# Will this change to a Trainium2 kernel pass its check?

The kernel runs 3 model parts in a row (aimv2, helium, llama1b) on the 8 cores of one Trainium2 chip. It is written with Tile and Bass and kept as a source tree under src/, which a build step joins into one file. The check builds it, runs it in the instruction-level simulator with the race detector on, and compares the outputs with a reference. The source before the change passes.

## The change

~~~diff
--- a/src/aimv2/stages.py
+++ b/src/aimv2/stages.py
@@ -86,7 +86,6 @@
         for which in ("k", "v"):
             l_loads.side(nc, A, W, K.ins, which)
         l_loads.weights(nc, A, W, K.ins)
-        l_loads.cache(nc, A, W, K.ins, "V")
 def close(K):
     with K.section("aimv2_close") as (nc, A, L, W, R):
         for p in range(2):
--- a/src/llama1b/project.py
+++ b/src/llama1b/project.py
@@ -16,11 +16,10 @@
     ss = A.f32(other)[0:16, 0:1]
     n = L.pe.up(nc.tensor.matmul(ss, A["l_s16"][:, :], A["l_ones"][:, :], start=True, stop=True))
     L.pe.hold(nc.scalar, n)
-    norms.root(nc, A, L, ss, A["l_rs"][:, :], 2048, config.EPS)
+    n = norms.root(nc, A, L, ss, A["l_rs"][:, :], 2048, config.EPS)
     R.free(other, L.act)
-    bank = R.keep(R.take(nc.tensor))
-    L.pe.up(pe.group(nc, A.f32(bank)[0:16, 0:384], ((A["l_h"][:, j, :], A["l_w"][:, j, :]) for j in range(16))))
+    bank = R.take(nc.tensor)
+    q = L.pe.up(pe.group(nc, A.f32(bank)[0:16, 0:384], ((A["l_h"][:, j, :], A["l_w"][:, j, :]) for j in range(16))))
     L.ends(A, pe="l_h l_w l_s16 l_ones", act="l_rs eps")
-    L.pe.last(A.banks[bank])
-    return bank
+    return bank, q, n
 
--- a/src/llama1b/rope.py
+++ b/src/llama1b/rope.py
@@ -1,7 +1,9 @@
 from concourse import mybir
 from src.common import consts, evac
 ALU = mybir.AluOpType
-def turn(nc, A, L, R, bank):
+def turn(nc, A, L, R, bank, q, rs):
+    L.pe.hold(nc.vector, q)
+    L.act.hold(nc.vector, rs)
     psum, a, b = A.f32(bank)[0:16, :], A["l_a"], A["l_b"]
     x = psum[:, 0:320].rearrange("p (h c e) -> p h c e", h=5, c=2)
     def table(name, c):
--- a/src/llama1b/stages.py
+++ b/src/llama1b/stages.py
@@ -25,13 +25,11 @@
         projections.gain(nc, A, L)
         L.dve.hold(nc.sync, 1)
         W.depth = 12
+        loads.cache(nc, A, W, K.ins, "V")
         loads.output(nc, A, W, K.ins)
 def project(K):
     with K.section("llama1b_project") as (nc, A, L, W, R):
-        K.held = projections.run(nc, A, L, R)
-def turn(K):
-    with K.section("llama1b_rope") as (nc, A, L, W, R):
-        rope.turn(nc, A, L, R, K.held)
+        rope.turn(nc, A, L, R, *projections.run(nc, A, L, R))
 def place(K):
     with K.section("llama1b_place") as (nc, A, L, W, R):
         rope.place(nc, A, L, R, 0)
--- a/src/schedule.py
+++ b/src/schedule.py
@@ -34,28 +34,28 @@
         aimv2.result(K, 0)
         aimv2.result(K, 1)
         llama.keys(K, range(8))
-        K.warm(4)
+        K.warm(3)
         helium.project(K, 1)
         llama.merge(K)
         llama.gain(K)
         helium.turn(K, 1)
         llama.project(K)
+        K.warm(2)
+        llama.place(K)
         for i in (1, 2):
             helium.scores(K, i)
+        llama.scores(K)
         helium.divide(K, 1)
         helium.turn_weights(K, 1)
+        llama.exponents(K)
         helium.divide(K, 2)
+        llama.pairs(K, "V", (0,))
+        llama.divide(K)
         helium.mix(K, 1)
         helium.turn_weights(K, 2)
-        helium.mix(K, 2)
-        llama.turn(K)
-        llama.place(K)
-        llama.scores(K)
-        llama.exponents(K)
-        llama.pairs(K, "V", (0,))
-        llama.divide(K)
         llama.turn_weights(K)
         llama.pairs(K, "V", (1,))
+        helium.mix(K, 2)
         llama.mix(K)
         helium.output(K, 0)
         store(K, outs[0][:, :].rearrange("(i p) n -> p i n", p=128), K.A["a_y0A"][:, :, :])
~~~

## Review

The change moves the llama1b V cache load, merges rope into the project section, drops R.keep and reorders the schedule. In which order do the stages run before the change, and what stands around llama.project and llama.turn?

~~~text
$ cat -n src/schedule.py | sed -n '1,74p'
1	from src.aimv2 import config as a_config
2	from src.aimv2 import stages as aimv2
3	from src.common import consts, kit
4	from src.helium import config as h_config
5	from src.helium import stages as helium
6	from src.llama1b import config as l_config
7	from src.llama1b import stages as llama
8	def run(tc, ins, outs):
9	    K = kit.Kit(tc, ins, (consts.TENSORS, a_config.TENSORS, h_config.TENSORS, l_config.TENSORS))
10	    with K.exchanges():
11	        aimv2.attention(K)
12	        llama.constants(K)
13	        aimv2.output(K)
14	        aimv2.first_up(K)
15	        aimv2.down(K, 0, 0)
16	        aimv2.down(K, 0, 1)
17	        aimv2.second_up(K)
18	        aimv2.last_loads(K)
19	        aimv2.down(K, 1, 0)
20	        aimv2.down(K, 1, 1)
21	        K.warm(12)
22	        helium.project(K, 0)
23	        helium.turn(K, 0)
24	        helium.scores(K, 0)
25	        helium.divide(K, 0)
26	        aimv2.rows(K, 0)
27	        helium.turn_weights(K, 0)
28	        helium.mix(K, 0)
29	        aimv2.close(K)
30	        aimv2.rows(K, 1)
31	        llama.pairs(K, "K")
32	        helium.scout(K)
33	        helium.send(K, 0)
34	        aimv2.result(K, 0)
35	        aimv2.result(K, 1)
36	        llama.keys(K, range(8))
37	        K.warm(4)
38	        helium.project(K, 1)
39	        llama.merge(K)
40	        llama.gain(K)
41	        helium.turn(K, 1)
42	        llama.project(K)
43	        for i in (1, 2):
44	            helium.scores(K, i)
45	        helium.divide(K, 1)
46	        helium.turn_weights(K, 1)
47	        helium.divide(K, 2)
48	        helium.mix(K, 1)
49	        helium.turn_weights(K, 2)
50	        helium.mix(K, 2)
51	        llama.turn(K)
52	        llama.place(K)
53	        llama.scores(K)
54	        llama.exponents(K)
55	        llama.pairs(K, "V", (0,))
56	        llama.divide(K)
57	        llama.turn_weights(K)
58	        llama.pairs(K, "V", (1,))
59	        llama.mix(K)
60	        helium.output(K, 0)
61	        store(K, outs[0][:, :].rearrange("(i p) n -> p i n", p=128), K.A["a_y0A"][:, :, :])
62	        store_block(K, outs, 0)
63	        llama.output(K)
64	        helium.output(K, 1)
65	        helium.output(K, 2)
66	        store_block(K, outs, 1)
67	        llama.total(K)
68	        store_block(K, outs, 2)
69	        store(K, outs[2][:, :], K.A["l_y2"][:, :])
70	def store(K, out, src):
71	    with K.tc.If(K.pid == 0):
72	        K.nc.sync.dma_start(out=out, in_=src)
73	def store_block(K, outs, i):
74	    store(K, outs[1][i * 128:(i + 1) * 128, :], K.A[f"h_y1A{i}"][:, :, :].rearrange("p r n -> p (r n)"))
~~~

In src/schedule.py last_loads is at line 18 and llama.gain at line 40. What do the kit's sections, K.held and K.warm do?

~~~text
$ cat -n src/common/kit.py | sed -n '1,30p'
1	from contextlib import contextmanager
2	from concourse.mybir import EngineType as E
3	from src.common import arena, consts, exchange, lanes, pe, ring, stream
4	RECEIVED = ("a_mixS", "a_hmT0", "a_hmT1", "a_rp00", "a_rp01", "a_rp10", "a_rp11", "a_uT0", "a_uT1", "a_y0A", "h_x20", "h_x21", "h_scoutA", "h_x3A",
5	            "h_mixA0", "h_mixA1", "h_mixA2", "h_y1A0", "h_y1A1", "h_y1A2", "l_rp")
6	class Kit:
7	    def __init__(self, tc, ins, tables):
8	        self.tc, self.nc, self.ins = tc, tc.nc, ins
9	        self.A = arena.Arena(self.nc)
10	        self.A.plan(*tables)
11	        self.table = self.nc.inline_tensor(consts.table(), "consts")
12	        self.L = lanes.Lanes(tc, 12)
13	        self.W, self.R = stream.Stream(self.nc, self.A, self.L), ring.Ring(self.A, range(7))
14	        self.X, self.pid, self.held = None, None, None
15	    @contextmanager
16	    def exchanges(self):
17	        ordered = {E.PE, E.DVE, E.Pool, E.SP}
18	        self.nc.gpsimd.memset(self.A["l_rp"][:, :], 0.0)
19	        with self.tc.manual_schedule(engines=ordered), exchange.opened(self.tc, [self.A[n][:] for n in RECEIVED], 48) as self.X:
20	            yield
21	    def warm(self, count):
22	        with self.section("warm") as (nc, A, L, W, R):
23	            pe.warm(nc, A, L, count)
24	    @contextmanager
25	    def section(self, name):
26	        with self.L.section(name):
27	            self.W.open()
28	            self.R.open()
29	            self.A.ready.clear()
30	            yield self.nc, self.A, self.L, self.W, self.R
~~~

Lines 42 to 59 of src/schedule.py place llama.project and llama.turn nine stages apart, and the change joins them. How do the lane objects behind hold, up, last and ends count and wait?

~~~text
$ cat -n src/common/lanes.py | sed -n '1,35p'
1	from contextlib import contextmanager
2	class Lane:
3	    def __init__(self, home, name):
4	        self.home, self.sem, self.n, self.seen = home, home.tc.alloc_semaphore(name), 0, {}
5	    def up(self, ins, by=1):
6	        ins.then_inc(self.sem, by)
7	        self.n += by
8	        return self.n
9	    def hold(self, engine, n):
10	        if n > self.seen.get(engine.engine, 0):
11	            engine.wait_ge(self.sem, n)
12	            self.seen[engine.engine] = n
13	    def last(self, *tensors):
14	        self.home.done.setdefault((self.sem, self.n), []).extend(t[:] for t in tensors)
15	class Lanes:
16	    def __init__(self, tc, loads):
17	        self.tc, self.done = tc, None
18	        self.pe, self.act, self.dve, self.pool = (Lane(self, n) for n in ("pe", "act", "dve", "pool"))
19	        self.loads = [Lane(self, f"load{i}") for i in range(loads)]
20	    def ends(self, A, **names):
21	        for lane, text in names.items():
22	            if text:
23	                getattr(self, lane).last(*(A[name] for name in text.split()))
24	    @contextmanager
25	    def section(self, name):
26	        lanes = [self.pe, self.act, self.dve, self.pool, *self.loads]
27	        for lane in lanes:
28	            lane.n, lane.seen = 0, {}
29	        self.done = {}
30	        with self.tc.tile_critical(name=name, done=self.done):
31	            yield
32	            for lane in lanes:
33	                if lane.n:
34	                    self.done.setdefault((lane.sem, lane.n), [])
35	        self.done = None
~~~

The schedule shows the order of stages but not the bank handling. What do R.take, R.keep and R.free do, and what happens to a bank that is taken but not freed or kept?

~~~text
$ cat -n src/common/ring.py | sed -n '1,21p'
1	class Ring:
2	    def __init__(self, A, banks):
3	        self.A, self.banks, self.at, self.credit, self.kept = A, banks, 0, {}, set()
4	    def open(self):
5	        self.credit = {}
6	    def take(self, engine):
7	        while self.banks[self.at % len(self.banks)] in self.kept:
8	            self.at += 1
9	        bank = self.banks[self.at % len(self.banks)]
10	        self.at += 1
11	        if bank in self.credit:
12	            lane, n = self.credit.pop(bank)
13	            lane.hold(engine, n)
14	        return bank
15	    def keep(self, bank):
16	        self.kept.add(bank)
17	        return bank
18	    def free(self, bank, lane):
19	        self.kept.discard(bank)
20	        self.credit[bank] = (lane, lane.n)
21	        lane.last(self.A.banks[bank])
~~~

src/common/ring.py shows that keep reserves a bank until free, which also posts the credit. Lanes restart at zero per section. What does llama1b project.py do before the change, line by line?

~~~text
$ cat -n src/llama1b/project.py | sed -n '1,25p'
1	from concourse import mybir
2	from src.common import norms, pe
3	from src.llama1b import config
4	ALU = mybir.AluOpType
5	ACT = mybir.ActivationFunctionType
6	X = mybir.AxisListType.X
7	def gain(nc, A, L):
8	    x = A["h_x3A"][:, :, :, :].rearrange("q r n b -> q (r n) b")
9	    L.dve.up(nc.vector.tensor_tensor(out=A["l_h"][:, :, :], in0=x, in1=A["l_g"][:, :].unsqueeze(2).to_broadcast((128, 16, 16)), op=ALU.mult))
10	    s = L.act.up(nc.scalar.activation(out=A["l_sq"][:, :, :], in_=x, func=ACT.Square))
11	    L.act.hold(nc.vector, s)
12	    L.dve.up(nc.vector.tensor_reduce(out=A["l_s16"][:, :], in_=A["l_sq"][:, :, :].rearrange("p j b -> p b j"), axis=X, op=ALU.add))
13	    L.ends(A, act="h_x3A l_sq", dve="h_x3A l_h l_g l_sq l_s16")
14	def run(nc, A, L, R):
15	    other = R.take(nc.tensor)
16	    ss = A.f32(other)[0:16, 0:1]
17	    n = L.pe.up(nc.tensor.matmul(ss, A["l_s16"][:, :], A["l_ones"][:, :], start=True, stop=True))
18	    L.pe.hold(nc.scalar, n)
19	    norms.root(nc, A, L, ss, A["l_rs"][:, :], 2048, config.EPS)
20	    R.free(other, L.act)
21	    bank = R.keep(R.take(nc.tensor))
22	    L.pe.up(pe.group(nc, A.f32(bank)[0:16, 0:384], ((A["l_h"][:, j, :], A["l_w"][:, j, :]) for j in range(16))))
23	    L.ends(A, pe="l_h l_w l_s16 l_ones", act="l_rs eps")
24	    L.pe.last(A.banks[bank])
25	    return bank
~~~

The project file runs the norm and the projection in one section. The merged section now hands bank, q and the norm count to rope.turn. Which engines and lanes does rope.turn use, and where does it free the bank?

~~~text
$ cat -n src/llama1b/rope.py | sed -n '1,45p'
1	from concourse import mybir
2	from src.common import consts, evac
3	ALU = mybir.AluOpType
4	def turn(nc, A, L, R, bank):
5	    psum, a, b = A.f32(bank)[0:16, :], A["l_a"], A["l_b"]
6	    x = psum[:, 0:320].rearrange("p (h c e) -> p h c e", h=5, c=2)
7	    def table(name, c):
8	        return A[name][:, c, :].unsqueeze(1).to_broadcast((16, 5, 32))
9	    for c in range(2):
10	        L.dve.up(nc.vector.scalar_tensor_tensor(out=a[:, :, c, :], in0=x[:, :, c, :], scalar=A["l_rs"][:, :], in1=table("l_cos", c),
11	                                                op0=ALU.mult, op1=ALU.mult))
12	        n = L.dve.up(nc.vector.scalar_tensor_tensor(out=b[:, :, c, :], in0=x[:, :, 1 - c, :], scalar=A["l_rs"][:, :],
13	                                                    in1=table("l_sin", c), op0=ALU.mult, op1=ALU.mult))
14	    v = L.dve.up(nc.vector.tensor_scalar(out=A["l_v"][:, :], in0=psum[:, 320:384], scalar1=A["l_rs"][:, :], scalar2=None, op0=ALU.mult))
15	    R.free(bank, L.dve)
16	    L.dve.hold(nc.vector, n)
17	    n = L.dve.up(nc.vector.tensor_tensor(out=A["l_qk"][:, :, :], in0=a[:, :, :, :].rearrange("p h c e -> p h (c e)"),
18	                                         in1=b[:, :, :, :].rearrange("p h c e -> p h (c e)"), op=ALU.add))
19	    L.ends(A, dve="l_a l_b l_rs l_cos l_sin l_qk l_v")
20	def place(nc, A, L, R, at):
21	    one = consts.get(A, "ident", 16)[:, 0:16]
22	    L.dve.hold(nc.tensor, at)
23	    bank = R.take(nc.tensor)
24	    ps = A.f32(bank)[0:64, :]
25	    for g in range(5):
26	        last = nc.tensor.matmul(ps[:, g * 16:(g + 1) * 16], A["l_qk"][:, g, :], one, start=True, stop=True)
27	    n = L.pe.up(last)
28	    other = R.take(nc.tensor)
29	    vx = A.f32(other)[0:64, 0:64]
30	    v = L.pe.up(nc.tensor.matmul(vx, consts.get(A, "rep", 16), A["l_v"][:, :], start=True, stop=True))
31	    heads = ps[:, 0:64].rearrange("p (g b two) -> p b g two", g=4, two=2)
32	    L.pe.hold(nc.vector, n)
33	    for par in range(2):
34	        rows = slice(64 * par, 64 * par + 64)
35	        block = A["l_Q"][rows, :].rearrange("p (a b) -> p a b", b=72)[:, :, 4 * par:4 * par + 4]
36	        L.dve.up(nc.vector.tensor_copy(out=block, in_=heads[:, :, :, par]))
37	    for par in range(2):
38	        n = L.dve.up(nc.vector.tensor_copy(out=A["l_kn"][64 * par:64 * par + 64, :], in_=ps[:, 64 + par:80:2]))
39	    R.free(bank, L.dve)
40	    L.pe.hold(nc.scalar, v)
41	    evac.copy(nc, L, "act", A["l_vx"][:, :, :], vx.unsqueeze(1).to_broadcast((64, 2, 64)))
42	    R.free(other, L.act)
43	    L.pe.last(A["l_qk"], A["l_v"], A["consts"])
44	    L.act.last(A["l_vx"])
45	    L.dve.last(A["l_Q"], A["l_kn"])
~~~

The merged section calls norms.root and uses its return value as a count on the act lane. Does norms.root return a count at all, and on which lane?

~~~text
$ cat -n src/common/norms.py | sed -n '1,22p'
1	from concourse import mybir
2	ALU = mybir.AluOpType
3	ACT = mybir.ActivationFunctionType
4	TABLES = "natural_log_exp_and_others"
5	EPS = {1e-5: 0, 1e-6: 1}
6	def constants(nc, A, L):
7	    for value, c in EPS.items():
8	        L.pool.up(nc.gpsimd.memset(A["eps"][:, c:c + 1], value))
9	    L.pool.up(nc.gpsimd.memset(A["ones"][:, :], 1.0))
10	    L.pool.up(nc.gpsimd.memset(A["zeros"][:, :], 0.0))
11	    L.pool.last(A["eps"], A["ones"], A["zeros"])
12	    L.pool.hold(nc.scalar, L.pool.n)
13	    L.pool.hold(nc.tensor, L.pool.n)
14	def root(nc, A, L, sums, out, n, eps):
15	    rows = sums.shape[0]
16	    a = L.act.up(nc.scalar.activation(out=out, in_=sums, func=ACT.Ln, scale=1.0 / n, bias=A["eps"][0:rows, EPS[eps]:EPS[eps] + 1]))
17	    L.act.hold(nc.scalar, a)
18	    return L.act.up(nc.scalar.activation(out=out, in_=out, func=ACT.Exp, scale=-0.5))
19	def square_sum(nc, L, x, junk, out):
20	    return L.act.up(nc.scalar.activation(out=junk, in_=x, func=ACT.Square, accum_out=out))
21	def scale_rows(nc, L, out, x, factor):
22	    return L.dve.up(nc.vector.tensor_scalar(out=out, in0=x, scalar1=factor, scalar2=None, op0=ALU.mult))
~~~

norms.root returns the act count. The change moves loads.cache for V into llama.gain. Which sections in this file load the cache, and what depth does the stream use there?

~~~text
$ cat -n src/llama1b/stages.py | sed -n '1,59p'
1	from src.llama1b import cache, loads
2	from src.llama1b import mix as mixing
3	from src.llama1b import output as projection
4	from src.llama1b import project as projections
5	from src.llama1b import rope
6	from src.llama1b import scores as scoring
7	def constants(K):
8	    with K.section("llama1b_constants") as (nc, A, L, W, R):
9	        cache.constants(nc, A, L)
10	def pairs(K, which, halves=(0, 1)):
11	    with K.section("llama1b_pairs") as (nc, A, L, W, R):
12	        for c in halves:
13	            cache.pairs(nc, A, L, W, which, c)
14	def keys(K, which):
15	    with K.section("llama1b_keys") as (nc, A, L, W, R):
16	        for a in which:
17	            cache.turn(nc, A, L, R, a, "act", 0)
18	def merge(K):
19	    with K.section("llama1b_merge") as (nc, A, L, W, R):
20	        cache.angles(nc, A, L, W)
21	        for which in ("k", "v"):
22	            cache.merge(nc, A, L, W, which)
23	def gain(K):
24	    with K.section("llama1b_gain") as (nc, A, L, W, R):
25	        projections.gain(nc, A, L)
26	        L.dve.hold(nc.sync, 1)
27	        W.depth = 12
28	        loads.output(nc, A, W, K.ins)
29	def project(K):
30	    with K.section("llama1b_project") as (nc, A, L, W, R):
31	        K.held = projections.run(nc, A, L, R)
32	def turn(K):
33	    with K.section("llama1b_rope") as (nc, A, L, W, R):
34	        rope.turn(nc, A, L, R, K.held)
35	def place(K):
36	    with K.section("llama1b_place") as (nc, A, L, W, R):
37	        rope.place(nc, A, L, R, 0)
38	def scores(K):
39	    with K.section("llama1b_scores") as (nc, A, L, W, R):
40	        K.held = scoring.run(nc, A, L, R)
41	def exponents(K):
42	    with K.section("llama1b_exponents") as (nc, A, L, W, R):
43	        scoring.exponents(nc, A, L, R, *K.held)
44	def divide(K):
45	    with K.section("llama1b_divide") as (nc, A, L, W, R):
46	        scoring.divide(nc, A, L)
47	def turn_weights(K):
48	    with K.section("llama1b_turn") as (nc, A, L, W, R):
49	        mixing.turn(nc, A, L, R)
50	def mix(K):
51	    with K.section("llama1b_mix") as (nc, A, L, W, R):
52	        mixing.run(nc, A, L, R)
53	def output(K):
54	    with K.section("llama1b_output") as (nc, A, L, W, R):
55	        projection.parts(nc, A, L, R, 0)
56	    K.X.to_first(K.A["l_rp"][:, :], lambda r: [(K.A["l_rp"][16 * r:16 * r + 16, :], K.A["l_yp"][:, :])])
57	def total(K):
58	    with K.section("llama1b_total") as (nc, A, L, W, R):
59	        projection.total(nc, A, L, R, projection.residual(nc, A, L, R))
~~~

The moved load is issued through l_loads.cache. Which tensors does that function fill, and in how many pieces?

~~~text
$ cat -n src/llama1b/loads.py | sed -n '1,22p'
1	def small(nc, A, W, ins):
2	    W.load("l_g", ins["llama1b_g_a"][:].rearrange("(r q n) -> q r n", r=8, n=2), part=A["l_g"][:, :].rearrange("q (r n) -> q r n", n=2))
3	    for c, name in enumerate(("llama1b_cos", "llama1b_sin")):
4	        W.load("l_cs", ins[name][0:1, :].to_broadcast((16, 32)), part=A["l_cs"][:, c, :], key=("l_cs", c))
5	def cache(nc, A, W, ins, which):
6	    src = ins[f"llama1b_{which.lower()}_past"][:, 0, :, :].rearrange("b (p j) e -> p b j e", j=4)
7	    for c in range(4):
8	        part = slice(4 * c, 4 * c + 4)
9	        W.load("l_" + which, src[:, part, :, :], part=A["l_" + which][:, part, :, :], key=("l_" + which, c))
10	def weights(nc, A, W, ins):
11	    for n in range(2):
12	        for c in range(2):
13	            W.load("l_w", ins["llama1b_w_q"][:, :].rearrange("(r q n) m -> q n r m", r=8, n=2)[:, n, 4 * c:4 * c + 4, :],
14	                   part=A["l_w"][:, 8 * c + n:8 * c + 8:2, 0:256], key=("l_w", n, c))
15	def side(nc, A, W, ins, which):
16	    W.load("l_w" + which, ins["llama1b_w_" + which][:, :].rearrange("(r q n) m -> q r (n m)", r=8, n=2),
17	           part=A["l_w" + which][:, :, :].rearrange("q (r n) m -> q r (n m)", n=2))
18	def output(nc, A, W, ins):
19	    w = ins["llama1b_w_o"][:, :].rearrange("(a p) n -> p a n", p=128)
20	    for c in range(4):
21	        cols = slice(512 * c, 512 * c + 512)
22	        W.load("l_wo", w[:, :, cols], part=A["l_wo"][:, :, cols], key=("l_wo", c))
~~~

The loads run through the stream W, whose depth is set to 12 in gain. How does the stream pick a lane, wait for earlier loads and record completion?

~~~text
$ cat -n src/common/stream.py | sed -n '1,27p'
1	class Stream:
2	    def __init__(self, nc, A, lanes):
3	        self.nc, self.A, self.lanes = nc, A, lanes
4	        self.at, self.ticket, self.past, self.sent, self.depth = 0, {}, set(), [], len(lanes.loads)
5	    def open(self):
6	        self.past |= set(self.ticket)
7	        self.ticket, self.sent = {}, []
8	    def load(self, name, src, part=None, key=None, queue=None):
9	        engine = queue or self.nc.sync
10	        lane = self.lanes.loads[self.at % len(self.lanes.loads)]
11	        self.at += 1
12	        if lane.n:
13	            lane.hold(engine, lane.n)
14	        if len(self.sent) >= self.depth:
15	            before, n = self.sent[-self.depth]
16	            before.hold(engine, n)
17	        dst = self.A[name][:] if part is None else part
18	        lane.up(engine.dma_start(out=dst, in_=src), 16)
19	        self.sent.append((lane, lane.n))
20	        self.ticket[key or name] = (lane, lane.n)
21	        lane.last(self.A[name])
22	    def hold(self, engine, *keys):
23	        for key in keys:
24	            assert key in self.ticket or key in self.past, key
25	            if key in self.ticket:
26	                lane, n = self.ticket[key]
27	                lane.hold(engine, n)
~~~

Stream.load alternates 12 load lanes and posts each load on its tensor. The V halves of cache.pairs read l_V later. Which engine reads l_V, what does pairs write, and how does it wait?

~~~text
$ cat -n src/llama1b/cache.py | sed -n '1,34p'
1	from src.common import consts, evac, pe
2	def constants(nc, A, L):
3	    L.pool.up(nc.gpsimd.memset(A["l_Q"][:, :], 0.0))
4	    L.pool.up(nc.gpsimd.memset(A["l_ones"][:, :], 1.0))
5	    L.pool.last(A["l_Q"], A["l_ones"])
6	def angles(nc, A, L, W):
7	    W.hold(nc.gpsimd, ("l_cs", 0), ("l_cs", 1))
8	    for c in range(2):
9	        L.pool.up(nc.gpsimd.tensor_copy(out=A["l_cos"][:, c, :], in_=A["l_cs"][:, 0, :]))
10	        L.pool.up(nc.gpsimd.tensor_scalar_mul(A["l_sin"][:, c, :], A["l_cs"][:, 1, :], 1.0 if c else -1.0))
11	    L.pool.last(A["l_cs"], A["l_cos"], A["l_sin"])
12	def merge(nc, A, L, W, which):
13	    W.hold(nc.vector, "l_w" + which)
14	    at = 256 if which == "k" else 320
15	    L.dve.up(nc.vector.tensor_copy(out=A["l_w"][:, :, at:at + 64], in_=A["l_w" + which][:, :, :]))
16	    L.dve.last(A["l_w"], A["l_w" + which])
17	def pairs(nc, A, L, W, which, c):
18	    W.hold(nc.vector, ("l_" + which, 2 * c), ("l_" + which, 2 * c + 1))
19	    out = A["l_K2"][:, 4 * c:4 * c + 4, :, :, :] if which == "K" else A[f"l_V2{c}"][:, :, :, :, :]
20	    src = A["l_" + which][:, 8 * c:8 * c + 8, :, :].rearrange("p (a two) j e -> p a two j e", two=2)
21	    L.dve.up(nc.vector.tensor_copy(out=out.rearrange("p a j two e -> p a two j e"), in_=src))
22	    L.dve.last(A["l_" + which], A["l_K2" if which == "K" else f"l_V2{c}"])
23	def turn(nc, A, L, R, a, on, at):
24	    L.dve.hold(nc.tensor, at)
25	    bank = R.take(nc.tensor)
26	    out = A.f32(bank)
27	    n = L.pe.up(pe.turn(nc, [out[:, j * 128:(j + 1) * 128] for j in range(4)],
28	                        [A["l_K2"][:, a, j, :, :].rearrange("p two e -> p (two e)") for j in range(4)], consts.get(A, "ident")))
29	    lane = L.dve if on == "dve" else L.act
30	    L.pe.hold(nc.vector if on == "dve" else nc.scalar, n)
31	    evac.copy(nc, L, on, A["l_KT"][:, a, :], out)
32	    R.free(bank, lane)
33	    lane.last(A["l_KT"])
34	    L.pe.last(A["l_K2"], A["consts"])
~~~

The cache file shows pairs, angles and merge, with their engines. K.held is set by llama.scores and used by llama.exponents, with helium divide and turn_weights now between. Which banks does scoring.run hold for exponents, and are they kept?

~~~text
$ cat -n src/llama1b/scores.py | sed -n '1,34p'
1	from concourse import mybir
2	from src.common import consts, pe
3	from src.llama1b import config
4	ALU = mybir.AluOpType
5	ACT = mybir.ActivationFunctionType
6	X = mybir.AxisListType.X
7	def run(nc, A, L, R):
8	    new, old = R.keep(R.take(nc.tensor)), R.keep(R.take(nc.tensor))
9	    q = [A["l_Q"][:, a * 64:a * 64 + 64] for a in range(8)]
10	    pe.group(nc, A.f32(new)[0:64, 0:1], ((q[a], A["l_kn"][:, a:a + 1]) for a in range(8)))
11	    L.pe.up(pe.group(nc, A.f32(old)[0:64, :], ((q[a], A["l_KT"][:, a, :]) for a in range(8))))
12	    L.pe.last(A["l_Q"], A["l_kn"], A["l_KT"], A.banks[new], A.banks[old])
13	    return new, old
14	def exponents(nc, A, L, R, new, old):
15	    st, p, s, sn = A["l_stat"], A["l_p"], A.f32(old)[0:64, :], A.f32(new)[0:64, 0:1]
16	    L.dve.up(nc.vector.tensor_reduce(out=st[:, 0:1], in_=s, axis=X, op=ALU.max))
17	    L.dve.up(nc.vector.tensor_copy(out=st[:, 1:2], in_=sn))
18	    R.free(new, L.dve)
19	    L.dve.last(A.banks[old])
20	    L.dve.hold(nc.vector, L.dve.n)
21	    n = L.dve.up(nc.vector.tensor_scalar(out=st[:, 2:3], in0=st[:, 0:1], scalar1=st[:, 1:2], scalar2=-config.SCALE, op0=ALU.max, op1=ALU.mult))
22	    L.dve.hold(nc.scalar, n)
23	    L.act.up(nc.scalar.activation(out=p[:, :], in_=s, func=ACT.Exp, bias=st[:, 2:3], scale=config.SCALE, accum_out=st[:, 3:4]))
24	    R.free(old, L.act)
25	    L.act.up(nc.scalar.activation(out=st[:, 4:5], in_=st[:, 1:2], func=ACT.Exp, bias=st[:, 2:3], scale=config.SCALE))
26	    L.ends(A, act="l_p l_stat", dve="l_stat")
27	def divide(nc, A, L):
28	    st, p, one = A["l_stat"], A["l_p"], consts.get(A, "ident", 64)[:, 0:64]
29	    L.dve.hold(nc.vector, L.dve.up(nc.vector.tensor_tensor(out=st[:, 5:6], in0=st[:, 3:4], in1=st[:, 4:5], op=ALU.add)))
30	    L.dve.hold(nc.vector, L.dve.up(nc.vector.reciprocal(out=st[:, 6:7], in_=st[:, 5:6])))
31	    L.dve.up(nc.vector.tensor_scalar(out=p[:, :], in0=p[:, :], scalar1=st[:, 6:7], scalar2=None, op0=ALU.mult))
32	    L.dve.last(p)
33	    L.dve.up(nc.vector.tensor_scalar(out=A["l_dg"][:, :], in0=one, scalar1=st[:, 4:5], scalar2=st[:, 6:7], op0=ALU.mult, op1=ALU.mult))
34	    L.ends(A, dve="l_stat l_dg consts")
~~~

Does the changed kernel run through the check?

## Verdict

1. The change joins llama.project and rope.turn in one section, drops keep, moves the l_V loads into gain and reorders stages.
2. Lost section edge: rope's DVE reads of the bank and l_rs stood in a section of their own. Now rope holds DVE on pe 2 (the ss matmul is 1, the group is 2) and on act 2, which norms.root returns after Ln (1) and Exp (2). Both orders are covered.
3. Bank: rope frees it on dve at 5, after two passes of two operations and l_v; these follow the PE hold. Key dve 6 covers l_qk and l_v for place.
4. Scores keeps its banks until exponents; Ring.take skips them meanwhile.
5. l_V: the 6 loads of last_loads and 8 of gain fill lanes s to s+13, modulo 12, the same total of 14. Gain's eight lanes differ, and depth 12 blocks none. Each cache load is listed under l_V, so the later pairs section waits. In gain SP waits for dve 1, earlier on DVE than pairs: no cycle.
6. Lane counts start at zero in each section.
7. Open: ACT's order, left to Tile, was not traced. The kernel likely passes.

Forecast: passes.

## The check

~~~text
tile_stack_aimv2_helium_llama1b.py: 43 modules, 1438 lines
Relative error of output 0 in the simulator: 3.955e-03
Relative error of output 1 in the simulator: 6.541e-03
Relative error of output 2 in the simulator: 7.869e-03
1 passed
~~~

## What the pass rests on

The check printed 1 passed, with relative errors 3.955e-03, 6.541e-03 and 7.869e-03, so the changed kernel is sound there. The wait on pe for q replaced the section edge before rope's bank reads. What does the check report when that one wait is taken away?

In the merged project section, L.pe.hold(nc.vector, q) in src/llama1b/rope.py makes DVE wait for pe 2, the increment on the last matmul of the 16-matmul group that fills the bank. Tile adds no waits between instructions of one body, so the old section edge no longer orders this. Without the hold, DVE keeps the wait for act 2, which follows only the ss matmul at pe 1. The scalar_tensor_tensor reads of the bank and the group's writes are then unordered, which likely fails as a data race on PSUM.

~~~diff
--- a/src/llama1b/rope.py
+++ b/src/llama1b/rope.py
@@ -2,7 +2,6 @@
 from src.common import consts, evac
 ALU = mybir.AluOpType
 def turn(nc, A, L, R, bank, q, rs):
-    L.pe.hold(nc.vector, q)
     L.act.hold(nc.vector, rs)
     psum, a, b = A.f32(bank)[0:16, :], A["l_a"], A["l_b"]
     x = psum[:, 0:320].rearrange("p (h c e) -> p h c e", h=5, c=2)
~~~

Data race: the race detector likely reports a RaceCondition between a PE matmul of the group writing a PSUM bank and a DVE scalar_tensor_tensor in rope.turn reading it.

~~~text
tile_stack_aimv2_helium_llama1b.py: 43 modules, 1437 lines
E   concourse.bass_interp.WorkerRaceCondition: Worker process crashed during simulation: 2 (exit code 1), 3 (exit code 1), 4 (exit code 1), 5 (exit code 1), 6 (exit code 1)
E   Worker 2 raised bass_rust.PsumBankConflict: PSUM bank conflict (core 1): DVE READ(bank6) and the earlier PE WRITE(bank6) both use PSUM bank 6, partitions 0-31, and nothing orders them: the earlier instruction is PE instruction #718 and engine DVE is only synchronized with PE instructions through #704. Two engines may not access one 2048-byte PSUM bank within the same 32-partition quadrant at the same time, reads included and whether or not their bytes overlap (here partitions 0-15 on PE and 0-15 on DVE): the bank is one single-ported RAM per partition and the hardware does not arbitrate. On trn2 the NEFF runs to completion and NRT reports TRAINIUM_NC_ERROR_TYPE_PSUM_COLLISION (NRT_EXEC_COMPLETED_WITH_ERR, code 1004), a colliding read can return corrupted data and a colliding Activation or DVE write is mostly dropped; measured for every pairing of a PE write, an Activation read or write and a DVE read or write in one block, clean across quadrants and across banks. Order the two with a semaphore wait, or put them on different banks. (neuron-cc's scheduler fences such pairs, in a pa
E   Prior Instruction I-2333 :  PE Matmult out=[dt.float32@bank6_set:[[512, 16], [1, 384]]] in=[dt.bfloat16@timed_kernel/l_w_110_set+4992:[[6144, 128], [1, 384]], dt.bfloat16@timed_kernel/l_h_224_set+208:[[256, 128], [1, 16]]] start_tensor_calc=False stop_tensor_calc=False tile_size=(128, 32) tile_position=(0, 0)  layer=timed_kernel
E   Current Instruction I-2337 : DVE TensorScalarPtr wait:S[dve]>=130 out=[dt.float32@timed_kernel/l_a_137_set:[[320, 16], [64, 5], [1, 32]]] in=[dt.float32@bank6_set:[[512, 16], [64, 5], [1, 32]], dt.float32@timed_kernel/l_rs_228_set:[[1, 16], [1, 1]], dt.float32@timed_kernel/l_cos_222_set:[[64, 16], [0, 5], [1, 32]]] op0=AluOpType.mult reverse0=False op1=AluOpType.mult reverse1=False apply_transpose=False is_tensor_scalar_addr=False is_scalar_tensor_tensor=True is_tensor_tensor_scan=False negate_second_output=False  update:S[dve]++1 layer=timed_kernel
E   Prior WRITE AP: PhysicalAccessPattern(ap=[[512, 16], [1, 384]], offset=0, dtype=dt.float32, dynamic_ap_info=None, memref='bank6', memsetref='bank6_set', shape_register=None, bass_ap=None)
E   Current READ AP: PhysicalAccessPattern(ap=[[512, 16], [64, 5], [1, 32]], offset=0, dtype=dt.float32, dynamic_ap_info=None, memref='bank6', memsetref='bank6_set', shape_register=None, bass_ap=None)
E   Prior Instruction Traceback:
E     File "test_sim_stack_aimv2_helium_llama1b.py", line 1161, in test_tile_stack_aimv2_helium_llama1b
E       _rtest()
E     File "test_sim_stack_aimv2_helium_llama1b.py", line 867, in test_tile_stack_aimv2_helium_llama1b
E       _ret = tile_stack_aimv2_helium_llama1b_kernel(tc, ins, outs)
E     File "src/main.py:14, in tile_stack_aimv2_helium_llama1b_kernel
E       schedule__run(tc, ins, outs)
E     File "src/schedule.py:42, in schedule__run
E       llama1b_stages__project(K)
E     File "src/llama1b/stages.py:32, in llama1b_stages__project
E       llama1b_rope__turn(nc, A, L, R, *llama1b_project__run(nc, A, L, R))
E     File "src/llama1b/project.py:22, in llama1b_project__run
E       q = L.pe.up(common_pe__group(nc, A.f32(bank)[0:16, 0:384], ((A["l_h"][:, j, :], A["l_w"][:, j, :]) for j in range(16))))
E     File "src/common/pe.py:5, in common_pe__group
E       last = nc.tensor.matmul(out, lhsT, rhs, start=n == 0, stop=n == len(pairs) - 1)
E   Current Instruction Traceback:
E     File "test_sim_stack_aimv2_helium_llama1b.py", line 1161, in test_tile_stack_aimv2_helium_llama1b
E       _rtest()
E     File "test_sim_stack_aimv2_helium_llama1b.py", line 867, in test_tile_stack_aimv2_helium_llama1b
E       _ret = tile_stack_aimv2_helium_llama1b_kernel(tc, ins, outs)
E     File "src/main.py:14, in tile_stack_aimv2_helium_llama1b_kernel
E       schedule__run(tc, ins, outs)
E     File "src/schedule.py:42, in schedule__run
E       llama1b_stages__project(K)
E     File "src/llama1b/stages.py:32, in llama1b_stages__project
E       llama1b_rope__turn(nc, A, L, R, *llama1b_project__run(nc, A, L, R))
E     File "src/llama1b/rope.py:11, in llama1b_rope__turn
E       L.dve.up(nc.vector.scalar_tensor_tensor(out=a[:, :, c, :], in0=x[:, :, c, :], scalar=A["l_rs"][:, :], in1=table("l_cos", c),
E   (The other workers' errors are in this exception's `raised`, and on stderr.)
1 failed
~~~

## Why

In the merged project section, L.pe.hold(nc.vector, q) in src/llama1b/rope.py makes DVE wait for pe 2, the increment on the last of 16 matmuls that fill the projection bank. The changed kernel passed with that line. Without it, worker 2 raised PsumBankConflict: a PE write of that group and rope's first DVE read of bank6 had no order between them. The wait on act for l_rs remained, but it follows the ss matmul at pe 1, not the group. The runs do not isolate the act wait, the moved l_V loads or the new stage order.

Rope's reads of the projection bank held when ordered behind the group's last matmul, by the bank's pe entry at the section edge before the change and by the hold after it, and failed with neither.

Read before the verdict: src/schedule.py:1-74, src/common/kit.py:1-30, src/common/lanes.py:1-35, src/common/ring.py:1-21, src/llama1b/project.py:1-25, src/llama1b/rope.py:1-45, src/common/norms.py:1-22, src/llama1b/stages.py:1-59, src/llama1b/loads.py:1-22, src/common/stream.py:1-27, src/llama1b/cache.py:1-34, src/llama1b/scores.py:1-34.
